# Will this change to a Trainium2 kernel pass its check?

The kernel runs 3 model parts in a row (electra, cnx2, lstm) on the 8 cores of one Trainium2 chip. It is written with Tile and Bass and kept as a source tree under src/, which a build step joins into one file. The check builds it, runs it in the instruction-level simulator with the race detector on, and compares the outputs with a reference. The source before the change passes.

## The change

~~~diff
--- a/src/cnx2/chain.py
+++ b/src/cnx2/chain.py
@@ -5,11 +5,11 @@
 from src.electra.config import FIRST
 FILL = {
     ("share", 0): ([("electra attend b", 3), ("cnx2 diagonals 1", 2)], 0),
-    ("sizes", 0): ([("cnx2 diagonals 1", 1)], 4),
-    ("down", 0): ([("cnx2 diagonals 1", 3), ("electra b", 1)], 4),
-    ("share", 1): ([("electra b", 3)], 1),
-    ("sizes", 1): ([], 4),
-    ("down", 1): ([("electra b", 1)], 4),
+    ("sizes", 0): ([("electra b", 1), ("cnx2 diagonals 1", 1)], 2),
+    ("down", 0): ([("electra b", 2), ("cnx2 diagonals 1", 3)], 1),
+    ("share", 1): ([("electra b", 3), ("lstm prepare", 7)], 0),
+    ("sizes", 1): ([("electra b", 1)], 2),
+    ("down", 1): ([("electra b", 2)], 1),
 }
 def fill(env, stage, b):
     work, dummies = FILL[stage, b]
--- a/src/schedule.py
+++ b/src/schedule.py
@@ -38,8 +38,8 @@
         first_round(env)
         plan_loads(env)
         e_chain.run(env)
+        env.side.add("lstm prepare", l_load.prepare(env))
         c_chain.run(env)
-        env.side.add("lstm prepare", l_load.prepare(env))
         l_chain.run(env)
         env.exchange.close()
 
~~~

## Review

The diff moves the addition of the side work "lstm prepare" ahead of c_chain.run and changes the FILL table in src/cnx2/chain.py. This read is to find out how fill uses the table and where its calls stand in the chain.

~~~text
$ cat -n src/cnx2/chain.py | sed -n '1,80p'
1	from src.cnx2 import conv, down, emit, fold, load, respond, up, window
2	from src.cnx2.config import PIECES
3	from src.common.warm import warm
4	from src.electra import emit as e_emit
5	from src.electra.config import FIRST
6	FILL = {
7	    ("share", 0): ([("electra attend b", 3), ("cnx2 diagonals 1", 2)], 0),
8	    ("sizes", 0): ([("cnx2 diagonals 1", 1)], 4),
9	    ("down", 0): ([("cnx2 diagonals 1", 3), ("electra b", 1)], 4),
10	    ("share", 1): ([("electra b", 3)], 1),
11	    ("sizes", 1): ([], 4),
12	    ("down", 1): ([("electra b", 1)], 4),
13	}
14	def fill(env, stage, b):
15	    work, dummies = FILL[stage, b]
16	    for name, quanta in work:
17	        env.side.go(name, quanta)
18	    warm(env, dummies)
19	def convolve(env, b, ready=lambda p: None):
20	    norm = conv.start(env, b)
21	    ready(0)
22	    for p, piece in enumerate(PIECES):
23	        if p + 1 < len(PIECES):
24	            ready(p + 1)
25	        conv.conv(env, b, norm, piece)
26	        if p:
27	            norm.add(PIECES[p - 1])
28	    norm.add(PIECES[-1])
29	    return norm
30	def run(env):
31	    env.side.add("electra emit a", e_emit.emit(env, FIRST))
32	    norm = convolve(env, 0)
33	    for b in range(2):
34	        conv.share(env, b, norm)
35	        env.stream.advance(f"c_hall_{b}_2")
36	        fill(env, "share", b)
37	        if b == 0:
38	            load.prepare_bias(env, 0)
39	            window.residual(env)
40	        else:
41	            fold.residual(env)
42	        up.up(env, b)
43	        env.stream.advance(f"c_sizes_{b}")
44	        fill(env, "sizes", b)
45	        respond.respond(env, b)
46	        down.down(env, b)
47	        env.stream.advance(f"c_got_{b}_2")
48	        if b == 0:
49	            load.prepare_bias(env, 1)
50	            fill(env, "down", 0)
51	            norm = convolve(env, 1, lambda p: fold.fold(env, 0, p))
52	        else:
53	            env.rounds["third"]()
54	            fill(env, "down", 1)
55	            for p in range(len(PIECES)):
56	                fold.fold(env, 1, p)
57	                emit.hand_over(env, p)
~~~

The lines of src/cnx2/chain.py show that fill calls env.side.go per stage and then warm, and that fill stands after conv.share, up.up and down.down of each block. This read is to find out what src/schedule.py runs before, between and after the chains.

~~~text
$ cat -n src/schedule.py | sed -n '1,80p'
1	from src.cnx2 import chain as c_chain
2	from src.cnx2 import load as c_load
3	from src.cnx2 import up as c_up
4	from src.cnx2.config import SHARDS as C_SHARDS
5	from src.common import consts
6	from src.common.arena import Arena
7	from src.common.exchange import Exchange
8	from src.common.pipeline import Pipeline
9	from src.common.stream import Stream
10	from src.common.warm import warm
11	from src.common.weave import Side
12	from src.electra import chain as e_chain
13	from src.electra import load as e_load
14	from src.electra import project as e_project
15	from src.electra.config import SHARDS as E_SHARDS
16	from src.loads import plan_loads
17	from src.lstm import chain as l_chain
18	from src.lstm import load as l_load
19	from src.lstm.config import SHARDS as L_SHARDS
20	from src.memory import ORDER, PLAN, settle
21	from src.rounds import first_round, second_round, third_round
22	SHARDS = E_SHARDS | C_SHARDS | L_SHARDS
23	def run(env, stack):
24	    nc, tc = env.nc, env.tc
25	    env.arena = Arena(tc, stack, settle(PLAN), ORDER)
26	    env.exchange, env.stream, env.side = Exchange(env), Stream(env), Side()
27	    env.rounds = {"second": lambda: second_round(env), "third": lambda: third_round(env)}
28	    env.pipes = {name: Pipeline(env, name) for name in ("chain", "side")}
29	    with tc.manual_schedule():
30	        e_load.first(env)
31	        consts.make(env)
32	        warm(env, 11)
33	        env.ranks = {"sync": nc.sync.partition_id(), "vector": nc.vector.partition_id(), "gpsimd": nc.gpsimd.partition_id()}
34	        e_project.set_ones(env)
35	        c_load.edges(env)
36	        c_up.clear_edges(env)
37	        l_load.clear_pads(env)
38	        first_round(env)
39	        plan_loads(env)
40	        e_chain.run(env)
41	        c_chain.run(env)
42	        env.side.add("lstm prepare", l_load.prepare(env))
43	        l_chain.run(env)
44	        env.exchange.close()
~~~

src/schedule.py makes "lstm prepare" of l_load.prepare. This search is to find out what the prepare generator in src/lstm/load.py contains and which functions stand near it.

~~~text
$ grep -rnE '.*' src/lstm/load.py
1:import concourse.bass as bass
2:from src.common import vectors
3:from src.common.env import ALU
4:from src.lstm.config import BANKS, D, GATES, GROUPS, KT, OWN, SEQ, SLIM, WIDE, XK
5:from src.lstm.plan import HID
6:def mine(env, weight, gate=0):
7:    return weight[:, bass.ds(env.ranks["sync"] * OWN + gate * D, OWN)]
8:def by_unit(name, tile, weight):
9:    rows = weight.rearrange("(r k u) c -> r u k c", r=8, k=KT)
10:    return [(name, tile[SLIM * r : SLIM * (r + 1)], rows[r]) for r in range(8)]
11:def loads(env):
12:    i = {n.removeprefix("lstm_"): v for n, v in env.ins.items() if n.startswith("lstm_")}
13:    t, at = env.tile, bass.ds(env.ranks["gpsimd"] * OWN, OWN)
14:    w_in = []
15:    for g in range(GATES):
16:        for name, lo in (("l_in", 0), ("l_in2", 768)):
17:            w_in.append((name, t(name)[:, :, g, :], mine(env, i["w_in"][lo : lo + 768, :], g).rearrange("(k p) c -> p k c", p=128)))
18:    small = [("l_bin", t("l_bin")[:], i["b_in"][:].rearrange("(g c) -> g c", c=D).unsqueeze(0)[:, :, at])]
19:    for name, source in (("l_h", "h0"), ("l_c0", "c0")):
20:        for j in range(GROUPS):
21:            small.append((name, t(name)[j * SEQ : (j + 1) * SEQ, :WIDE], i[source][:, j * WIDE : (j + 1) * WIDE]))
22:    small += vectors.loads(env, "l_hid", HID)
23:    small += [(a, t(a)[:], i[b][:].unsqueeze(0)) for a, b in (("l_bo", "b_o"), ("l_bdown", "b_mdown"))]
24:    small += [(a, t(a)[:], i[b][:].unsqueeze(0).broadcast_to([128, OWN])) for a, b in (("l_g", "g_m"), ("l_b", "b_m"))]
25:    back = [load for g in range(GATES) for load in by_unit("l_back", t("l_back")[:, :, g, :], mine(env, i["w_back"][:, :], g))]
26:    out = by_unit("l_wo", t("l_wo")[:], i["w_o"][:, :])
27:    up = by_unit("l_up", t("l_up")[:], i["w_mup"][:, :])
28:    wide = i["w_mdown"][:, :].rearrange("(k p) c -> p k c", p=128)
29:    down = [("l_down", t("l_down")[:, k : k + 4], wide[:, k : k + 4]) for k in range(0, 24, 4)]
30:    return {"in": w_in, "small": small, "back": back, "out": out, "up": up, "down": down}
31:def clear_pads(env):
32:    env.nc.gpsimd.memset(env.tile("l_h")[:, WIDE:], 0.0)
33:def prepare(env):
34:    nc = env.nc
35:    vectors.turn(env, "l_hid", BANKS["prepare"])
36:    nc.vector.tensor_copy(env.tile("l_gc")[:, 1], env.tile("l_c0")[:])
37:    yield
38:    for k in range(XK):
39:        nc.vector.tensor_tensor(env.tile("l_in")[:, k], env.tile("l_in")[:, k], env.tile("l_in2")[:, k], ALU.add)
40:        yield
~~~

Lines 33 to 40 of src/lstm/load.py show that prepare turns l_hid through bank BANKS["prepare"], copies l_c0 into l_gc, then adds l_in2 into l_in on the vector engine. Line 6 of src/schedule.py pointed to src/common/arena.py for the bank allocation. This read is to find out how bank and turn place PSUM tiles.

~~~text
$ cat -n src/common/arena.py | sed -n '1,70p'
1	import concourse.bass as bass
2	from src.common.env import BF16, F32
3	SBUF_BYTES = 207 * 1024
4	BANK_BYTES = 2048
5	BANKS = 8
6	SIZE = {BF16: 2, F32: 4}
7	def width(shape, dtype):
8	    n = SIZE[dtype]
9	    for d in shape[1:]:
10	        n *= d
11	    return -(-n // 32) * 32
12	def lay_out(plan, order):
13	    at = {stage: i for i, stage in enumerate(order)}
14	    placed, offsets = [], {}
15	    for name, (shape, dtype, first, last) in sorted(plan.items(), key=lambda kv: (-width(*kv[1][:2]), kv[0])):
16	        a, b, w = at[first], at[last], width(shape, dtype)
17	        assert a <= b, name
18	        busy = sorted((lo, hi) for lo, hi, c, d in placed if not (d < a or b < c))
19	        spot = 0
20	        for lo, hi in busy:
21	            if spot + w <= lo:
22	                break
23	            spot = max(spot, hi)
24	        offsets[name] = spot
25	        placed.append((spot, spot + w, a, b))
26	        assert spot + w <= SBUF_BYTES, f"{name}: SBUF is full at {spot + w}"
27	    return offsets, max(hi for _, hi, _, _ in placed)
28	class Arena:
29	    def __init__(self, tc, stack, plan, order):
30	        self.plan, self.tiles, self.lasting = plan, {}, {}
31	        self.offsets, self.used = lay_out(plan, order)
32	        self.sbuf = stack.enter_context(tc.tile_pool(name="arena", bufs=1))
33	        self.psum = stack.enter_context(tc.tile_pool(name="banks", bufs=1, space=bass.MemoryType.PSUM))
34	        self.turns = {}
35	    def tile(self, name):
36	        if name not in self.tiles:
37	            shape, dtype, _, _ = self.plan[name]
38	            self.tiles[name] = self.sbuf.tile(list(shape), dtype, name=name, tag=name, offset=self.offsets[name])
39	        return self.tiles[name]
40	    def bank(self, at, shape, dtype=F32, name="bank"):
41	        assert at * BANK_BYTES + width(shape, dtype) <= BANKS * BANK_BYTES
42	        return self.psum.tile(list(shape), dtype, name=f"{name}_{at}", tag=f"{name}_{at}_{self.count()}", offset=at * BANK_BYTES)
43	    def fixed(self, key, at, shape, dtype=F32):
44	        if key not in self.lasting:
45	            self.lasting[key] = self.bank(at, shape, dtype, name=key)
46	        return self.lasting[key]
47	    def count(self):
48	        self.turns["n"] = self.turns.get("n", 0) + 1
49	        return self.turns["n"]
50	    def turn(self, banks, shape, dtype=F32, name="turn"):
51	        k = self.turns[banks] = self.turns.get(banks, -1) + 1
52	        return self.bank(banks[k % len(banks)], shape, dtype, name)
~~~

arena.py places banks by offset alone. This read is to find out in src/electra/chain.py what the quanta of "electra b" and "electra attend b" are.

~~~text
$ cat -n src/electra/chain.py | sed -n '1,70p'
1	from src.cnx2 import load as c_load
2	from src.cnx2 import window as c_window
3	from src.common.env import ACT
4	from src.common.warm import warm
5	from src.common.weave import run_all
6	from src.electra import emit, load, mix, mlp, output, project, scores
7	from src.electra.config import FIRST, PARTS, SECOND
8	def attend_b(env):
9	    run_all(scores.weights(env, SECOND))
10	    env.nc.scalar.preload_act_table(ACT.Gelu_apprx_tanh)
11	    yield
12	    yield from mix.mix(env, SECOND)
13	    mix.send(env, SECOND)
14	    yield
15	def rest_of_b(env):
16	    yield from output.project_out(env, SECOND)
17	    yield from mlp.mlp(env, SECOND)
18	def run(env):
19	    side = env.side
20	    project.project(env)
21	    tops = scores.row_max(env, FIRST)
22	    for _ in range(FIRST.tiles):
23	        next(tops)
24	    project.project_v(env)
25	    run_all(tops)
26	    load.prepare_vectors(env)
27	    run_all(scores.weights(env, FIRST))
28	    env.nc.scalar.preload_act_table(ACT.Gelu_apprx_tanh)
29	    for part in PARTS:
30	        project.residual(env, part)
31	    run_all(mix.mix(env, FIRST))
32	    mix.send(env, FIRST)
33	    env.stream.advance("e_got_a")
34	    env.rounds["second"]()
35	    tops = scores.row_max(env, SECOND)
36	    for _ in range(SECOND.tiles):
37	        next(tops)
38	    load.prepare_bias(env)
39	    run_all(c_load.prepare_vectors(env))
40	    out = output.project_out(env, FIRST)
41	    next(out)
42	    run_all(out)
43	    run_all(tops)
44	    side.add("electra attend b", attend_b(env))
45	    side.add("cnx2 diagonals 0", c_load.diagonals(env, 0))
46	    side.add("cnx2 diagonals 1", c_load.diagonals(env, 1))
47	    for k, _ in enumerate(mlp.mlp(env, FIRST)):
48	        side.go("cnx2 diagonals 0", k in (0, 1, 3, 4))
49	    c_window.own_columns(env, env.tile("e_yT_a")[:])
50	    emit.hand_over(env, FIRST)
51	    env.stream.advance("c_edges")
52	    side.finish("cnx2 diagonals 0")
53	    side.go("electra attend b")
54	    warm(env, 1)
55	    side.add("electra b", rest_of_b(env))
56	    c_window.window(env)
~~~

Lines 15 to 17 of src/electra/chain.py make "electra b" from output.project_out and mlp.mlp of SECOND; attend_b (lines 8 to 14) runs the score weights, one preload, mix and send. This read is to find out the quanta and banks of src/electra/output.py.

~~~text
$ grep -rnE '.*' src/electra/output.py
1:from src.common.env import ALU
2:from src.common.norms import ColumnNorm
3:from src.common.transposes import flip
4:from src.common.views import spread
5:from src.electra.config import EPS, K
6:from src.electra.load import chan
7:def tiles(env, part):
8:    return lambda name: env.tile(f"e_{name}_{part.name}")
9:def project_out(env, part):
10:    nc, n, t = env.nc, part.each, tiles(env, part)
11:    got, norm = t("got")[:].rearrange("p h e -> p (h e)"), ColumnNorm(env, f"e_n1_{part.name}", part.banks["sums"], chan(env, "g_a"), EPS)
12:    flip(env, t("mixT")[:], [got[:, k * 128 : (k + 1) * 128] for k in range(K)], part.banks["flip"], nc.vector.tensor_copy)
13:    ps = env.arena.bank(part.banks["out"], [128, K, n], name="out")
14:    for c in range(K):
15:        for k in range(K):
16:            nc.tensor.matmul(ps[:, c, :], lhsT=env.tile("e_wo")[:, k, c * 128 : (c + 1) * 128], rhs=t("mixT")[:, k, :], start=k == 0, stop=k == K - 1)
17:    for what in ("ub", "u"):
18:        nc.vector.tensor_tensor(norm.tile(what)[:], ps[:], t("res")[:], ALU.add)
19:    norm.add(range(K))
20:    yield
21:    norm.normalize()
22:    norm.scaled(t("h")[:])
23:    yield
24:    norm.scaled(t("res")[:])
25:    nc.vector.tensor_tensor(t("res")[:], t("res")[:], spread(env.tile("e_bsum")[:], 2, n), ALU.add)
~~~

The prepare stage reads l_in, l_in2, l_c0 and l_hid, which loads fill, and src/schedule.py calls plan_loads before the chains. This search is to find out in src/loads.py when those loads are planned and released.

~~~text
$ grep -rnE '.*' src/loads.py
1:from src.cnx2 import load as c_load
2:from src.common.stream import LIMIT
3:from src.electra import load as e_load
4:from src.lstm import load as l_load
5:def plan_loads(env):
6:    ll = l_load.loads(env)
7:    small, now = e_load.loads(env)
8:    env.stream.vectors(small + c_load.vector_loads(env))
9:    env.stream.vectors_later = {"e_got_a": ll["small"]}
10:    env.stream.load(now)
11:    rest = c_load.loads(env, 0) + c_load.loads(env, 1) + ll["in"] + ll["back"] + ll["out"] + ll["up"] + ll["down"]
12:    sizes = {"e_got_a": 3.1, "c_edges": 0.9, "c_hall_0_2": 0.6, "c_sizes_0": 0.7, "c_got_0_2": 1.4, "c_hall_1_2": 0.9, "c_sizes_1": 0.75}
13:    env.stream.plan({key: (mb * 1e6, LIMIT) for key, mb in sizes.items()} | {"l_xin_2": (0, 300_000)}, rest)
~~~

src/loads.py line 11 lists the planned loads in the order cnx2 0, cnx2 1, ll["in"], ll["back"] and so on, and lines 12 and 13 set sizes per advance key, so prepare may now precede the loads of l_in. The sizes of the streamed loads follow from the tile shapes and constants. This search is to find out the constants in src/cnx2/config.py.

~~~text
$ grep -rnE '.*' src/cnx2/config.py
1:C, HIDDEN, POS, TAPS = 768, 3072, 384, 7
2:CT = C // 128
3:OWN, HALO = 48, 3
4:WIN = OWN + 2 * HALO
5:PADDED = POS + 2 * HALO
6:HT = 3
7:MINE = HT * 128
8:EPS = 1e-6
9:SPLIT = ("core_a", "core_b", "hbm")
10:SHARDS = {}
11:for b in "01":
12:    SHARDS |= {f"cnx2_w_up{b}": (None, SPLIT), f"cnx2_b_up{b}": (SPLIT,), f"cnx2_grn{b}": (SPLIT,), f"cnx2_w_down{b}": (SPLIT, None)}
13:CHANNEL = [(f"cnx2_{n}{b}", 7 if n == "taps" else 1) for b in "01" for n in ("taps", "g_a", "b_a", "b_down", "ls")]
14:HID = [(f"cnx2_{n}{b}", 1) for b in "01" for n in ("b_up", "grn")]
15:PIECES = [(0, 1), (2, 3), (4, 5)]
16:BANKS = {"prepare": (5, 6), "piece": (0, 1, 2), "sums": (3, 4), "up": (0, 1, 2), "total": 3, "down": (0, 1, 2, 3, 4)}
~~~

Each l_in load takes 768 rows and OWN columns (src/lstm/load.py, lines 7, 16 and 17). This search is to find out the value of OWN and the prepare banks in src/lstm/config.py.

~~~text
$ grep -rnE '.*' src/lstm/config.py
1:D, GATES, SEQ, STEPS, OWN = 1536, 4, 32, 12, 192
2:GROUPS, WIDE, SLIM = 4, 48, 16
3:KT = 12
4:XK = 6
5:HIDDEN, MINE = 3072, 384
6:HT = MINE // 128
7:EPS = 1e-5
8:SPLIT = ("core_a", "core_b", "hbm")
9:SHARDS = {
10:    "lstm_h0": (None, SPLIT),
11:    "lstm_c0": (None, SPLIT),
12:    "lstm_w_o": (None, SPLIT),
13:    "lstm_b_o": (SPLIT,),
14:    "lstm_g_m": (SPLIT,),
15:    "lstm_b_m": (SPLIT,),
16:    "lstm_w_mup": (None, SPLIT),
17:    "lstm_b_mup": (SPLIT,),
18:    "lstm_w_mdown": (None, SPLIT),
19:    "lstm_b_mdown": (SPLIT,),
20:}
21:CHUNKS = ((0, 4), (4, 4), (8, 3), (11, 1))
22:BANKS = {"prepare": (5, 6), "gates": (0, 1), "proj": (2, 3), "flip": (4,), "up": (5,), "down": (6, 6, 0, 1)}
23:def slot(kt):
24:    j, t = divmod(kt, 3)
25:    return (2 * j + t, 0) if t < 2 else (2 * j, 1)
~~~

By src/loads.py and the shapes, l_in is wholly handed out by c_sizes_0, which precedes share 1. The banks of part SECOND, with those of cnx2, decide which of the banks the stages share while electra b runs beside cnx2. This search is to find out the part definitions in src/electra/config.py.

~~~text
$ grep -rnE '.*' src/electra/config.py
1:from dataclasses import dataclass
2:D, HEADS, DIM, HIDDEN, ROWS = 512, 8, 64, 2048, 640
3:K = D // 128
4:KH = HIDDEN // 128
5:KEYS = ROWS // 128
6:EPS = 1e-5
7:SCALE = 0.125
8:SPLIT = ("core_a", "core_b", "hbm")
9:@dataclass(frozen=True)
10:class Part:
11:    name: str
12:    row: int
13:    each: int
14:    col: int
15:    pipe: str
16:    banks: dict
17:    @property
18:    def cols(self):
19:        return 8 * self.each
20:    @property
21:    def tiles(self):
22:        return self.cols // 128
23:FIRST = Part("a", 256, 48, 0, "chain", dict(scores=(0, 2), keys=(4, 5, 6), mix=(0, 1), row=4, flip=(2, 3), out=4, sums=(2, 3), up=(0, 1, 2, 3), down=4))
24:SECOND = Part("b", 0, 32, 384, "side", dict(scores=(5,), keys=(5, 6), mix=(5, 6), row=5, flip=(5, 6), out=5, sums=(6, 6), up=(5, 6), down=5))
25:PARTS = (FIRST, SECOND)
26:SHARDS = {f"electra_{n}": (None, SPLIT) for n in ("w_q", "w_k", "w_v")} | {f"electra_{n}": (SPLIT,) for n in ("b_q", "b_k", "b_v")}
27:CHANNEL = [(f"electra_{n}", 1) for n in ("b_o", "g_a", "b_a", "b_down", "g_m", "b_m")]
28:PROJECT = {"flip": (0, 1, 2), "qk": (3, 4), "v": 5, "vectors": (5, 6)}
~~~

SECOND has sums in bank 6, and prepare_bias(env, 1) now lies between quantum 1 and 2 of electra b. The mean is held over the first yield; the turn counter of (5, 6) decides where prepare_bias(env, 1) lands. This search is to find out which places in the source take a turn or call flip.

~~~text
$ grep -rnE 'arena\.(turn|bank|fixed)\(|flip\(|add_through\(|vectors\.turn\(|prepare_bias|PROJECT' src
src/electra/mix.py:7:        ps = env.arena.turn(part.banks["mix"], [n, 4, 65], name="mix")
src/electra/chain.py:38:    load.prepare_bias(env)
src/electra/config.py:28:PROJECT = {"flip": (0, 1, 2), "qk": (3, 4), "v": 5, "vectors": (5, 6)}
src/electra/output.py:12:    flip(env, t("mixT")[:], [got[:, k * 128 : (k + 1) * 128] for k in range(K)], part.banks["flip"], nc.vector.tensor_copy)
src/electra/output.py:13:    ps = env.arena.bank(part.banks["out"], [128, K, n], name="out")
src/electra/mlp.py:12:    ps = env.arena.turn(part.banks["up"], [128, GROUP, n], name="up")
src/electra/mlp.py:26:    ps, last = env.arena.bank(part.banks["down"], [128, K, n], name="down"), (KH - 1, K - 1)
src/electra/project.py:5:from src.electra.config import K, KEYS, PARTS, PROJECT
src/electra/project.py:11:        flip(env, xT[:, :, t * 128 : (t + 1) * 128], [x[:, t, k * 128 : (k + 1) * 128] for k in range(K)], PROJECT["flip"], copy)
src/electra/project.py:15:    ps = env.arena.turn(PROJECT["qk"], [128, part.cols], name="qk")
src/electra/project.py:22:    ps = env.arena.bank(PROJECT["v"], [128, KEYS, 64], name="v")
src/electra/scores.py:7:        ps = env.arena.turn(part.banks["scores"], [128, 2, 512], name="scores")
src/electra/scores.py:14:    row = env.arena.bank(part.banks["row"], [1, part.tiles, 128], name="maxrow")
src/electra/scores.py:22:        ps = env.arena.turn(part.banks["keys"], [128, part.cols], name="keys")
src/electra/load.py:4:from src.electra.config import CHANNEL, HIDDEN, KH, PARTS, PROJECT
src/electra/load.py:29:    vectors.turn(env, "e_chan", PROJECT["vectors"])
src/electra/load.py:31:def prepare_bias(env):
src/electra/load.py:33:    flip(env, b_up[:].unsqueeze(1), [env.tile("e_bup_rows")[:]], PROJECT["vectors"], env.nc.vector.tensor_copy)
src/electra/load.py:34:    vectors.add_through(env, b_up[:], env.tile("e_up"), chan(env, "b_a", "bf"), PROJECT["vectors"])
src/electra/emit.py:11:    flip(env, y[:].rearrange("p (k c) -> p k c", c=128), [yT[:, k, :] for k in range(K)], (5, 6), nc.scalar.copy)
src/cnx2/down.py:10:        banks = [env.arena.turn(BANKS["down"], [128, n], name="down") for _ in piece]
src/cnx2/chain.py:38:            load.prepare_bias(env, 0)
src/cnx2/chain.py:49:            load.prepare_bias(env, 1)
src/cnx2/respond.py:7:    ps = env.arena.bank(BANKS["total"], [128, 8 * HT], name="total")
src/cnx2/conv.py:9:    u = env.arena.turn(BANKS["piece"], [128, len(piece), OWN], name="conv")
src/cnx2/fold.py:8:    ps = env.arena.turn(BANKS["piece"], [128, len(piece), got.shape[3]], name="fold")
src/cnx2/up.py:13:    ps = [env.arena.turn(BANKS["up"], [128, 8, OWN], name="up") for _ in range(HT)]
src/cnx2/load.py:24:    vectors.turn(env, "c_chan", BANKS["prepare"])
src/cnx2/load.py:26:    vectors.turn(env, "c_hid", BANKS["prepare"])
src/cnx2/load.py:35:def prepare_bias(env, b):
src/cnx2/load.py:36:    vectors.add_through(env, hid(env, f"b_up{b}"), env.tile(f"c_up_{b}"), chan(env, f"b_a{b}", "bf"), BANKS["prepare"])
src/cnx2/emit.py:16:        flip(env, rows[:, half].rearrange("p (k c) -> p k c", c=128), [y[:, k, :] for k in range(CT)], (5, 6), nc.scalar.copy)
src/common/warm.py:5:    nc, ps = env.nc, env.arena.fixed("junk", JUNK_BANK, [128, 512], F32)
src/common/warm.py:9:    ps = env.arena.fixed("junk", JUNK_BANK, [128, 512], F32)
src/common/transposes.py:2:def flip(env, out, blocks, banks, copy, rows=None):
src/common/transposes.py:5:    ps = env.arena.turn(banks, [width, len(blocks), n + n % 2], BF16, name="flip")
src/common/vectors.py:20:    flip(env, bf[:], blocks, banks, env.nc.vector.tensor_copy)
src/common/vectors.py:30:def add_through(env, out, w, bias, banks):
src/common/vectors.py:32:    ps = env.arena.turn(banks, [128, tiles], name="bias")
src/common/norms.py:38:                self.mean = self.env.arena.turn(self.banks, [128, n], name="mean")
(49 lines in all)
~~~

Counting the turns of (5, 6) with KEYS = 5 puts prepare_bias(env, 1) at bank 5 beside the mean in bank 6, if hand_over takes no turn. This search is to find out hand_over's place in src/electra.

~~~text
$ grep -rnE '(BF16|F32), |norm_plan\(|rows_plan\(|STAGES|def hand_over|def emit' src/electra
src/electra/plan.py:1:from src.common.env import BF16, F32
src/electra/plan.py:5:PLAN = rows_plan("e_chan", CHANNEL, D, "start", "e_rows_b") | {
src/electra/plan.py:6:    "e_x": ([128, KEYS, D], BF16, "start", "e_project"),
src/electra/plan.py:7:    "e_xT": ([128, K, ROWS], BF16, "start", "e_attend_b"),
src/electra/plan.py:8:    "e_wqk": ([128, K, 128], BF16, "start", "e_project"),
src/electra/plan.py:9:    "e_wv": ([128, K, 64], BF16, "start", "e_project"),
src/electra/plan.py:10:    "e_bqk": ([128, 1], BF16, "start", "e_project"),
src/electra/plan.py:11:    "e_bqk32": ([128, 1], F32, "start", "e_project"),
src/electra/plan.py:12:    "e_bv": ([1, 64], BF16, "start", "e_project"),
src/electra/plan.py:13:    "e_q": ([65, ROWS], BF16, "start", "e_attend_b"),
src/electra/plan.py:14:    "e_k": ([65, ROWS], BF16, "start", "e_attend_b"),
src/electra/plan.py:15:    "e_v": ([128, KEYS, 65], BF16, "start", "e_attend_b"),
src/electra/plan.py:16:    "e_wo": ([128, K, D], BF16, "start", "e_rows_b"),
src/electra/plan.py:17:    "e_up": ([128, K, HIDDEN], BF16, "start", "e_rows_b"),
src/electra/plan.py:18:    "e_down": ([128, KH, D], BF16, "start", "e_rows_b"),
src/electra/plan.py:19:    "e_bup_rows": ([KH, 128], BF16, "start", "e_rows_a"),
src/electra/plan.py:20:    "e_bup": ([128, KH], F32, "start", "e_rows_b"),
src/electra/plan.py:21:    "e_bsum": ([128, K], F32, "start", "e_rows_b"),
src/electra/plan.py:26:        f"e_max_{p.name}": ([128, 3], F32, attend, attend),
src/electra/plan.py:27:        f"e_p_{p.name}": ([128, KEYS, p.cols], BF16, attend, attend),
src/electra/plan.py:28:        f"e_rec_{p.name}": ([p.each, 2, 4], F32, attend, attend),
src/electra/plan.py:29:        f"e_mix_{p.name}": ([p.each, HEADS, 64], BF16, attend, rows),
src/electra/plan.py:30:        f"e_got_{p.name}": ([p.each, HEADS, 64], BF16, "start", rows),
src/electra/plan.py:31:        f"e_mixT_{p.name}": ([128, K, p.each], BF16, rows, rows),
src/electra/plan.py:32:        f"e_res_{p.name}": ([128, K, p.each], F32, attend, rows),
src/electra/plan.py:33:        f"e_h_{p.name}": ([128, K, p.each], BF16, rows, rows),
src/electra/plan.py:34:        f"e_hid_{p.name}": ([128, KH, p.each], BF16, rows, rows),
src/electra/plan.py:35:        f"e_yT_{p.name}": ([128, K, p.each], BF16, rows, f"e_emit_{p.name}"),
src/electra/plan.py:36:        f"e_y_{p.name}": ([p.each, D], BF16, rows, f"e_emit_{p.name}"),
src/electra/plan.py:38:    PLAN |= norm_plan(f"e_n1_{p.name}", K, p.each, rows, rows) | norm_plan(f"e_n2_{p.name}", K, p.each, rows, rows)
src/electra/plan.py:39:PLAN["e_edge"] = ([128, 2, K, 3], BF16, "e_rows_a", "c_window")
src/electra/emit.py:4:def hand_over(env, part):
src/electra/emit.py:9:def emit(env, part):
~~~

hand_over stands at line 4 of src/electra/emit.py and the flip at line 11 inside emit, so hand_over takes no turn, and prepare_bias(env, 1) lands at bank 5 beside the mean in bank 6.

## Verdict

1. The change moves electra b quanta to earlier fills, drops warm dummies and runs lstm prepare in share 1.
2. Bank 6, the risk that weighs most: add (norms.py 38) opens SECOND's mean in sizes 0; normalize comes in down 0 (output.py 21). prepare_bias(env, 1), chain.py line 49, now lies between. Turns of (5, 6) before it: e_chan 1, electra prepare_bias 2, cnx2 vectors 2, keys 5, mix 2, prepare_bias 0 1, output flip 1, together 14; hand_over takes none. Index 14 is even: bank 5, whose out tile was read in quantum 1. Closed.
3. l_in: eight loads of 294912 bytes follow cnx2 weights worth eight of that size. The limits 3.1, 0.9, 0.6 and 0.7 million admit 10, 3, 2 and 1 of these, so l_in is issued by c_sizes_0, before share 1. l_c0 and l_hid come at e_got_a. Closed.
4. Open: the exchange wait for e_got_b was not read through; weighed as likely sound.

Forecast: passes.

## The check

~~~text
tile_stack_electra_cnx2_lstm.py: 47 modules, 1432 lines
Relative error of output 0 in the simulator: 2.749e-03
Relative error of output 1 in the simulator: 4.247e-03
Relative error of output 2 in the simulator: 5.148e-03
1 passed
~~~

## What the pass rests on

The run passed, with the mean of SECOND open in bank 6 while prepare_bias(env, 1) took bank 5. This search is to find out in the tile library how a tile whose offset overlaps a live one is handled: waiting for its release, or overwriting it.

~~~text
$ grep -rnE '(release|overlap|tile slot|last use|offset).*' lib/concourse/tile.py
(library or docs, not printed)
~~~

The grep in lib/concourse/tile.py did not show what befalls overlapping pool tiles. This search is to find out what the docs say of tiles that take the place of live ones.

~~~text
$ grep -rnE '(overlap|same (bytes|offset|bank|tag|slot)|deadlocked|tile slot|waits? for .*release|offset=).*' docs
(library or docs, not printed)
~~~

The grep pointed to docs/trainium-docs/programming-models/02-tile.md lines 48 to 65, on tiles placed with offset=. This read is to find out whether the first write to such a tile waits for earlier tiles, and how long.

~~~text
$ cat -n docs/trainium-docs/programming-models/02-tile.md | sed -n '46,68p'
(library or docs, not printed)
~~~

On the wait, 02-tile.md line 48 says that Tile holds back the first write to an SBUF or PSUM tile placed with offset= for as long as tiles written earlier on those bytes are still to be used. This patch is to find out what the build does if the bias takes bank 6 while SECOND's mean is live there.

The turn of (5, 6) puts the bias tile of prepare_bias(env, 1) in bank 5 while SECOND's mean, opened in bank 6 by quantum 1 in sizes 0, waits for normalize in down 0. With bank 6 for both prepare_bias turns, the later up groups keep their parity. The first bias matmul then waits for the last use of the mean, the vector read in normalize, which stands behind add_through's vector addition, itself waiting for the bias matmuls. This cycle should stop Tile's scheduler at the build with a deadlock.

~~~diff
--- a/src/cnx2/load.py
+++ b/src/cnx2/load.py
@@ -33,5 +33,5 @@
         env.nc.vector.tensor_tensor(diag[:, c * TAPS : (c + 1) * TAPS, :], ident, spread(taps[:, c, :], 2, 128), ALU.mult)
         yield
 def prepare_bias(env, b):
-    vectors.add_through(env, hid(env, f"b_up{b}"), env.tile(f"c_up_{b}"), chan(env, f"b_a{b}", "bf"), BANKS["prepare"])
+    vectors.add_through(env, hid(env, f"b_up{b}"), env.tile(f"c_up_{b}"), chan(env, f"b_a{b}", "bf"), (6,))
 
~~~

~~~text
tile_stack_electra_cnx2_lstm.py: 47 modules, 1432 lines
E   concourse.bass_interp.DeadlockException: Deadlock detected!
E   Tile bias_6_1312 (needed by I-1313, InstMatmult from src/common/vectors.py:35) is waiting for a slot of tag 'bias_6_69' of pool 'banks' (bufs=1); live tiles on the bytes of that tag's free slots: mean_6_1186.
E   If tiles on the same bytes must be live at the same time, give one of them other bytes, for example with offset= or a larger ring window.
Core 0 deadlocked waiting for tile slot bias_6_1312 (space=PSUM, bytes=262144, tag=Some("bias_6_69_banks_98")) in I-1313
(cores stuck: [0]; every core's waits and its program are in check.log)
1 failed
~~~

## Why

In the changed kernel, quantum 1 of electra b opens SECOND's mean in PSUM bank 6 in sizes 0, and normalize reads it in down 0. Between them, src/cnx2/chain.py line 49 calls prepare_bias(env, 1), whose bias tile takes bank 5 by the counted turns. By 02-tile.md, an SBUF or PSUM tile placed with offset= gets its first write after the last use of the tiles written earlier on those bytes. With both cnx2 prepare_bias calls set to bank 6, the build deadlocked: bias_6_1312 waited on the live mean_6_1186. By the same count, that patch also moved SECOND's output flip to bank 5; the runs do not isolate the earlier lstm prepare.

In these runs, the kernel built where the bias of prepare_bias(env, 1) shared no bank with a live mean of electra b, and deadlocked where it did.

Read before the verdict: src/cnx2/chain.py:1-80, src/schedule.py:1-80, src/common/arena.py:1-70, src/electra/chain.py:1-70.
